# Will this change to a Trainium2 kernel pass its check?

The kernel runs 3 model parts in a row (vith, minicpm2, bitnet) on the 8 cores of one Trainium2 chip. It is written with Tile and Bass and kept as a source tree under src/, which a build step joins into one file. The check builds it, runs it in the instruction-level simulator with the race detector on, and compares the outputs with a reference. The source before the change passes.

## The change

~~~diff
--- a/src/bitnet/cache.py
+++ b/src/bitnet/cache.py
@@ -5,8 +5,7 @@
 def load_keys(k, stream):
     tile = k.buf("b_kn")
     src = k.ins["bitnet_k_past"].rearrange("b h s e -> (b h s) e").rearrange("(g p i) e -> p g i e", p=P, i=RUN)
-    half = PAIRS // RUN // 2
-    stream.fill(tile, [(tile[:, s, :, :], src[:, s, :, :]) for s in (slice(0, half), slice(half, PAIRS // RUN))])
+    stream.fill(tile, [(tile[:], src)])
 def load_values(k, stream):
     tile = k.buf("b_vn")
     src = k.ins["bitnet_v_past"].rearrange("b h (c i) e -> i c (b h) e", i=RUN)
--- a/src/bitnet/plan.py
+++ b/src/bitnet/plan.py
@@ -7,12 +7,12 @@
 SHARDS |= {f"bitnet_{n}": (ALL, None, None, None) for n in ("k_past", "v_past")}
 VECTORS = [("bitnet_g_a", c.TILES, P)]
 LOADS = [
-    Load("b_wqkv", "bitnet_w_q", pieces=2, cols=(0, Q_OWN)),
+    Load("b_wqkv", "bitnet_w_q", cols=(0, Q_OWN)),
     Load("b_wqkv", "bitnet_w_k", cols=(Q_OWN, Q_OWN + KV_OWN)),
     Load("b_wqkv", "bitnet_w_v", cols=(Q_OWN + KV_OWN, Q_OWN + 2 * KV_OWN)),
-    Load("b_wo", "bitnet_w_o", pieces=2),
-    Load("b_wg", "bitnet_w_gate", "(p k) n -> p k n", pieces=2),
-    Load("b_wu", "bitnet_w_up", "(p k) n -> p k n", pieces=2),
+    Load("b_wo", "bitnet_w_o"),
+    Load("b_wg", "bitnet_w_gate", "(p k) n -> p k n"),
+    Load("b_wu", "bitnet_w_up", "(p k) n -> p k n"),
 ]
 def plan(a):
     a.buf("b_kn", (P, PAIRS // 4, 4, c.HD), BF16, "v_attn", "v_ffnA")
--- a/src/common/stream.py
+++ b/src/common/stream.py
@@ -1,25 +1,29 @@
 from dataclasses import dataclass
-from src.common.dims import P
+from src.common.dims import P, size
 from src.common.order import wait_for
-RING = 6
+RING = 2
+PIECE = 256 * 1024
+DEPTH = 3
 @dataclass
 class Load:
     buf: str
     src: str
     layout: str = "(k p) n -> p k n"
     p: int = P
-    pieces: int = 1
     cols: tuple = ()
 class Stream:
     def __init__(self, k):
         self.k, self.n = k, 0
         self.sems = [k.tc.alloc_semaphore(f"stream{i}") for i in range(RING)]
     def fill(self, tile, copies, after=None):
-        sem = self.sems[self.n % RING]
+        sem, sync = self.sems[self.n % RING], self.k.nc.sync
         self.n += 1
-        with self.k.tc.tile_critical(name=f"load{self.n}", done={(sem, 16 * len(copies)): [tile[:]]}) as section:
-            for dst, src in copies:
-                self.k.nc.sync.dma_start(out=dst, in_=src).then_inc(sem, 16)
+        pieces = [p for dst, src in copies for p in split(dst, src)]
+        with self.k.tc.tile_critical(name=f"load{self.n}", done={(sem, 16 * len(pieces)): [tile[:]]}) as section:
+            for i, (dst, src) in enumerate(pieces):
+                if i >= DEPTH:
+                    sync.wait_ge(sem, 16 * (i - DEPTH + 1))
+                sync.dma_start(out=dst, in_=src).then_inc(sem, 16)
         if after is not None:
             wait_for(self.k, section, after, "this load must not compete with the exchange before")
     def issue(self, loads, gate=False):
@@ -28,12 +32,16 @@
             tile, copies = self.k.buf(buf), []
             for load in (x for x in loads if x.buf == buf):
                 src = self.k.ins[load.src].rearrange(load.layout, p=load.p)
-                n = src.shape[1]
                 a, b = load.cols or (0, src.shape[2])
-                for i in range(load.pieces):
-                    lo, hi = n * i // load.pieces, n * (i + 1) // load.pieces
-                    copies.append((tile[: load.p, lo:hi, a:b], src[:, lo:hi, :]))
+                copies.append((tile[: load.p, :, a:b], src))
             self.fill(tile, copies, after)
+def split(dst, src):
+    total = size(dst.dtype)
+    for d in dst.shape:
+        total *= d
+    k, n = dst.shape[1], -(-total // PIECE)
+    step = max(1, k // n)
+    return [(dst[:, i : min(i + step, k)], src[:, i : min(i + step, k)]) for i in range(0, k, step)]
 def burst(k, name, tile, copies, engine):
     sem = k.tc.alloc_semaphore(name)
     with k.tc.tile_critical(name=name, done={(sem, 16 * len(copies)): [tile[:]]}):
--- a/src/minicpm2/plan.py
+++ b/src/minicpm2/plan.py
@@ -11,10 +11,10 @@
     Load("m_wqkv", "minicpm2_w_q", cols=(0, Q)),
     Load("m_wqkv", "minicpm2_w_k", cols=(Q, Q + K)),
     Load("m_wqkv", "minicpm2_w_v", cols=(Q + K, Q + 2 * K)),
-    Load("m_wo", "minicpm2_w_o", "(p k) n -> p k n", pieces=6),
-    Load("m_wg", "minicpm2_w_gate", pieces=2),
-    Load("m_wu", "minicpm2_w_up", pieces=2),
-    Load("m_wdown", "minicpm2_w_down", p=c.FF_P, pieces=2),
+    Load("m_wo", "minicpm2_w_o", "(p k) n -> p k n"),
+    Load("m_wg", "minicpm2_w_gate"),
+    Load("m_wu", "minicpm2_w_up"),
+    Load("m_wdown", "minicpm2_w_down", p=c.FF_P),
 ]
 PHASES = {"A": ("v_ffnB", "m_qkvA", "m_qkvB", "m_ffnA", "m_ffnB"), "B": ("m_qkvA", "m_qkvB", "m_ffnA", "m_ffnB", "b_qkv")}
 def plan(a):
--- a/src/vith/plan.py
+++ b/src/vith/plan.py
@@ -21,9 +21,9 @@
     Load("v_wv", "vith_w_v", "(p k) n -> p k n"),
 ]
 LOADS = [
-    Load("v_wo", "vith_w_o", "(p k) n -> p k n", pieces=5),
-    Load("v_wup", "vith_w_up", pieces=2),
-    Load("v_wdown", "vith_w_down", pieces=2),
+    Load("v_wo", "vith_w_o", "(p k) n -> p k n"),
+    Load("v_wup", "vith_w_up"),
+    Load("v_wdown", "vith_w_down"),
 ]
 def plan(a):
     a.buf("v_x", (P, CHUNKS, c.D), BF16, "start", "v_qkv")
~~~

## Review

The change rewrites Stream.fill in src/common/stream.py: RING drops from 6 to 2, loads are cut into pieces, and a wait on the queue precedes each piece after the third. What does the present stream.py hold, and how do its semaphores and gates work?

~~~text
$ cat -n src/common/stream.py | sed -n '1,60p'
1	from dataclasses import dataclass
2	from src.common.dims import P
3	from src.common.order import wait_for
4	RING = 6
5	@dataclass
6	class Load:
7	    buf: str
8	    src: str
9	    layout: str = "(k p) n -> p k n"
10	    p: int = P
11	    pieces: int = 1
12	    cols: tuple = ()
13	class Stream:
14	    def __init__(self, k):
15	        self.k, self.n = k, 0
16	        self.sems = [k.tc.alloc_semaphore(f"stream{i}") for i in range(RING)]
17	    def fill(self, tile, copies, after=None):
18	        sem = self.sems[self.n % RING]
19	        self.n += 1
20	        with self.k.tc.tile_critical(name=f"load{self.n}", done={(sem, 16 * len(copies)): [tile[:]]}) as section:
21	            for dst, src in copies:
22	                self.k.nc.sync.dma_start(out=dst, in_=src).then_inc(sem, 16)
23	        if after is not None:
24	            wait_for(self.k, section, after, "this load must not compete with the exchange before")
25	    def issue(self, loads, gate=False):
26	        after = self.k.latest if gate else None
27	        for buf in dict.fromkeys(load.buf for load in loads):
28	            tile, copies = self.k.buf(buf), []
29	            for load in (x for x in loads if x.buf == buf):
30	                src = self.k.ins[load.src].rearrange(load.layout, p=load.p)
31	                n = src.shape[1]
32	                a, b = load.cols or (0, src.shape[2])
33	                for i in range(load.pieces):
34	                    lo, hi = n * i // load.pieces, n * (i + 1) // load.pieces
35	                    copies.append((tile[: load.p, lo:hi, a:b], src[:, lo:hi, :]))
36	            self.fill(tile, copies, after)
37	def burst(k, name, tile, copies, engine):
38	    sem = k.tc.alloc_semaphore(name)
39	    with k.tc.tile_critical(name=name, done={(sem, 16 * len(copies)): [tile[:]]}):
40	        for dst, src in copies:
41	            engine.dma_start(out=dst, in_=src).then_inc(sem, 16)
~~~

These lines show one semaphore per load, taken in turn from six, raised 16 per copy, with the total handed to tile_critical as done; they do not show who clears it. Hazards opened: a semaphore reused after 2 loads rather than 6, the new in-section wait being met by increments of different pieces, a blocked sync queue. Where in src/ are Stream, fill, issue, wait_for and latest used, so that the order of the loads and their neighbours on the sync engine can be listed?

~~~text
$ grep -rnE 'Stream\(|\.fill\(|\.issue\(|wait_for\(|\.latest|load_keys|load_values|stream' src
src/minicpm2/rope.py:2:from src.common.stream import burst
src/minicpm2/plan.py:3:from src.common.stream import Load
src/minicpm2/ffn.py:13:            k.latest = accumulate(nc, acc[:, i, :], [(k.buf(w)[:, m, cols], by_owner(h, m)) for m in range(c.TILES)])
src/minicpm2/qkv.py:12:        k.latest = accumulate(nc, acc[:, i, :], [(w[:, m, i * P : (i + 1) * P], in_order(hg, m, g)) for m in range(c.TILES)])
src/schedule.py:13:from src.common.stream import Stream
src/schedule.py:39:    stream = Stream(k)
src/schedule.py:40:    vith_start(k, stream)
src/schedule.py:42:    keys = vith_middle(k, stream)
src/schedule.py:43:    vith_to_minicpm2(k, stream, keys)
src/schedule.py:44:    minicpm2_to_bitnet(k, stream)
src/schedule.py:45:    bitnet(k, stream)
src/schedule.py:46:def vith_start(k, stream):
src/schedule.py:50:    stream.issue(v_plan.QKV_LOADS)
src/schedule.py:63:    stream.issue(v_plan.LOADS)
src/schedule.py:71:def vith_middle(k, stream):
src/schedule.py:72:    b_cache.load_keys(k, stream)
src/schedule.py:73:    stream.issue(m_plan.LOADS[:4])
src/schedule.py:81:def vith_to_minicpm2(k, stream, keys):
src/schedule.py:82:    loads = [(2 + i, call(stream.issue, [load], True), 0) for i, load in enumerate(m_plan.LOADS[4:])]
src/schedule.py:87:    run(weave(qkv, (1, call(stream.issue, b_plan.LOADS[:3], True), 0)))
src/schedule.py:89:def minicpm2_to_bitnet(k, stream):
src/schedule.py:90:    run(weave(m_qkv.heads(k, B), (1, call(b_cache.load_values, k, stream), 0)))
src/schedule.py:94:    ffn = [(2, m_out_proj.project(k, B), 0), *spread(second, 3), (9, call(stream.issue, b_plan.LOADS[3:4], True), 0)]
src/schedule.py:95:    ffn += [(10, call(v_handover.store, k), 0), (11, call(stream.issue, b_plan.LOADS[4:5], True), 0)]
src/schedule.py:101:def bitnet(k, stream):
src/schedule.py:103:    stream.issue(b_plan.LOADS[5:], True)
src/schedule.py:110:    b_plan.load_down(k, stream)
src/common/down.py:10:            k.latest = accumulate(k.nc, acc[:, m, :], [(w[: cfg.FF_P, f, cols], hid[: cfg.FF_P, f, :]) for f in range(cfg.FF_TILES)])
src/common/stream.py:16:        self.sems = [k.tc.alloc_semaphore(f"stream{i}") for i in range(RING)]
src/common/stream.py:24:            wait_for(self.k, section, after, "this load must not compete with the exchange before")
src/common/stream.py:26:        after = self.k.latest if gate else None
src/common/stream.py:36:            self.fill(tile, copies, after)
src/common/order.py:2:def wait_for(k, later, earlier, reason):
src/common/vectors.py:2:from src.common.stream import burst
src/common/kernel.py:8:        self.latest = None
src/common/kernel.py:18:            self.latest = self.nc.vector.tensor_copy(out, in_)
src/common/kernel.py:20:            self.latest = self.nc.scalar.copy(out, in_)
src/vith/norm_in.py:5:from src.common.stream import burst
src/vith/plan.py:3:from src.common.stream import Load
src/vith/ffn.py:12:        k.latest = accumulate(nc, acc, [(k.buf("v_wup")[:, i, cols], by_owner(h, i)) for i in range(c.TILES)])
(48 lines in all)
~~~

src/ shows the loads issued from src/schedule.py lines 50 to 110, plus load_keys and load_values; the semaphore rules stay open. Which page of docs/ explains tile_critical, done and semaphore reuse?

~~~text
$ grep -rnE 'tile_critical|done=|alloc_semaphore' docs
(library or docs, not printed)
~~~

The grep pointed to docs/trainium-docs/programming-models/02-tile.md lines 118 to 173, where done values are said to count from the entry of the section. What rules stand there for a wait in the body on a semaphore that several sections share?

~~~text
$ cat -n docs/trainium-docs/programming-models/02-tile.md | sed -n '114,178p'
(library or docs, not printed)
~~~

The page answers, for a semaphore listed in done=: its values count from the section's entry, the entry count is added to the body's own wait_ge, and the body's increments, those from other cores aside, are held back while the count of the section before is incomplete. That speaks for reuse by two semaphores; the wait inside one section stays open. What do the docs say the race detector reports when several DMA pieces in flight raise one semaphore?

~~~text
$ grep -rnE '[Rr]ace detector|semaphore race|SemaphoreRace|race_detect|in flight.*semaphore|semaphore.*in flight|complete out of order|out of order' docs
(library or docs, not printed)
~~~

The grep pointed to docs/trainium-docs/engines/05-dma-engines.md line 152: where two copies in flight share one semaphore, a wait meant for the earlier one can pass before that copy has fully landed. Does the passage around it say that such a wait is refused or only weak, and on what terms it is allowed?

~~~text
$ cat -n docs/trainium-docs/engines/05-dma-engines.md | sed -n '138,170p'
(library or docs, not printed)
~~~

The DMA page says that, with two copies in flight on one semaphore, a count of 16 can be reached before the first has fully landed, and advises one semaphore per slot in flight. Which loads split into more than DEPTH pieces depends on shapes. In src/minicpm2/plan.py, what shapes do the tiles m_wqkv, m_wo, m_wg, m_wu and m_wdown have?

~~~text
$ cat -n src/minicpm2/plan.py | sed -n '1,60p'
1	from src.common.dims import BF16, CHUNKS, CORES, F32, P
2	from src.common.groups import GROUPS
3	from src.common.stream import Load
4	from src.minicpm2.config import C as c
5	from src.minicpm2.config import K, Q, TURNED
6	ALL = ("core_a", "core_b", "hbm")
7	SHARDS = {f"minicpm2_{n}": (None, ALL) for n in ("w_q", "w_k", "w_v", "w_gate", "w_up")}
8	SHARDS["minicpm2_w_down"] = (ALL, None)
9	VECTORS = [("minicpm2_g_a", c.TILES, P), ("minicpm2_g_m", c.TILES, P)]
10	LOADS = [
11	    Load("m_wqkv", "minicpm2_w_q", cols=(0, Q)),
12	    Load("m_wqkv", "minicpm2_w_k", cols=(Q, Q + K)),
13	    Load("m_wqkv", "minicpm2_w_v", cols=(Q + K, Q + 2 * K)),
14	    Load("m_wo", "minicpm2_w_o", "(p k) n -> p k n", pieces=6),
15	    Load("m_wg", "minicpm2_w_gate", pieces=2),
16	    Load("m_wu", "minicpm2_w_up", pieces=2),
17	    Load("m_wdown", "minicpm2_w_down", p=c.FF_P, pieces=2),
18	]
19	PHASES = {"A": ("v_ffnB", "m_qkvA", "m_qkvB", "m_ffnA", "m_ffnB"), "B": ("m_qkvA", "m_qkvB", "m_ffnA", "m_ffnB", "b_qkv")}
20	def plan(a):
21	    a.buf("m_cs_rows", (P, 2, CHUNKS, TURNED), BF16, "start", "v_attn")
22	    a.buf("m_cs", (P, 2, 2, c.T), BF16, "start", "m_qkvB")
23	    a.buf("m_perm", (P, P), BF16, "start", "m_qkvB")
24	    a.buf("m_sign", (P, 3), F32, "start", "v_attn")
25	    a.buf("m_wqkv", (P, c.TILES, Q + 2 * K), BF16, "v_attn", "m_qkvB")
26	    a.buf("m_wo", (P, c.TILES, c.D), BF16, "v_attn", "m_ffnA")
27	    a.buf("m_wg", (P, c.TILES, c.FF_TILES * c.FF_P), BF16, "v_ffnA", "m_ffnB")
28	    a.buf("m_wu", (P, c.TILES, c.FF_TILES * c.FF_P), BF16, "v_ffnA", "m_ffnB")
29	    a.buf("m_wdown", (c.FF_P, c.FF_TILES, c.D), BF16, "v_ffnA", "m_ffnB")
30	    a.buf("m_qA", (P, c.T), BF16, "m_qkvA", "m_qkvB")
31	    a.buf("m_qB", (c.HD, c.T), BF16, "m_qkvA", "m_qkvB")
32	    a.buf("m_kk", (P, c.T), BF16, "m_qkvA", "m_qkvB")
33	    a.buf("m_v", (P, CHUNKS, c.HD), BF16, "m_qkvA", "m_qkvB")
34	    for g in GROUPS:
35	        n, (arrive, attn, out, ffn, leave) = g.mine, PHASES[g.name]
36	        a.buf(f"m_x{g.name}", (P, c.TILES, n), BF16, arrive, out)
37	        a.buf(f"m_h{g.name}", (P, c.TILES, n), BF16, arrive, attn)
38	        a.buf(f"m_mix{g.name}", (P, g.chunks, c.COLS), BF16, attn, out)
39	        a.buf(f"m_mixT{g.name}", (P, c.TILES, n), BF16, out, out)
40	        a.buf(f"m_x1{g.name}", (P, c.TILES, n), F32, out, leave)
41	        a.buf(f"m_h2{g.name}", (P, c.TILES, n), BF16, out, ffn)
42	        a.buf(f"m_hid{g.name}", (c.FF_P, c.FF_TILES, g.tokens), BF16, ffn, ffn)
43	        a.buf(f"m_part{g.name}", (P, CORES, c.TILES, n), BF16, ffn, leave)
44	        a.buf(f"m_y{g.name}", (P, c.TILES, n), BF16, leave, "b_attn")
45	        a.buf(f"m_rows{g.name}", (n, c.D), BF16, leave, "b_out")
~~~

Tile shapes are now known, all in bf16: m_wqkv, m_wo, m_wg and m_wu are (P, tiles, columns), m_wdown is (FF_P, tiles, columns). The config values remain to decide whether a load has more than three pieces. What are c.TILES, c.D, c.COLS and the rest?

~~~text
$ grep -rnE '^[A-Z_, ]+ =|= C\(|^ +(T|D|HD|HEADS|COLS|TILES|FF|FF_P|FF_TILES)\b.*[:=]|def (TILES|COLS|FF_TILES|HD|FF_P)|return' src
src/main.py:11:    return {**v_plan.SHARDS, **m_plan.SHARDS, **b_plan.SHARDS}
src/main.py:22:    return arena
src/minicpm2/config.py:2:C = Layer("minicpm2", T=512, D=1536, HEADS=3, HD=64, FF_P=120, FF_TILES=4, EPS=1e-6, SCALE=0.125, Y_SCALE=0.194)
src/minicpm2/config.py:3:TURNED = 32
src/minicpm2/config.py:4:Q, K = C.COLS, C.HD
src/minicpm2/plan.py:6:ALL = ("core_a", "core_b", "hbm")
src/minicpm2/plan.py:7:SHARDS = {f"minicpm2_{n}": (None, ALL) for n in ("w_q", "w_k", "w_v", "w_gate", "w_up")}
src/minicpm2/plan.py:9:VECTORS = [("minicpm2_g_a", c.TILES, P), ("minicpm2_g_m", c.TILES, P)]
src/minicpm2/plan.py:10:LOADS = [
src/minicpm2/plan.py:19:PHASES = {"A": ("v_ffnB", "m_qkvA", "m_qkvB", "m_ffnA", "m_ffnB"), "B": ("m_qkvA", "m_qkvB", "m_ffnA", "m_ffnB", "b_qkv")}
src/minicpm2/attention.py:8:    return q, k.buf("m_kk")[rows, :]
src/minicpm2/attention.py:17:        return mix[:, t - g.first, :].rearrange("p (h e) -> p h e", h=c.HEADS)
src/schedule.py:32:PHASES = [
src/schedule.py:36:DRAM = {"y0": (V.T, V.D), "y1": (M.T, M.D), "y2": (N.T, N.D)}
src/schedule.py:37:SENDS = 25
src/schedule.py:80:    return keys
src/common/down.py:3:PAIR = 2
src/common/down.py:18:    return acc
src/common/output.py:6:        return lambda rank: every[t * P + rank * OWN : t * P + (rank + 1) * OWN, :]
src/common/layer.py:5:    T: int
src/common/layer.py:6:    D: int
src/common/layer.py:7:    HEADS: int
src/common/layer.py:8:    HD: int
src/common/layer.py:9:    FF_P: int
src/common/layer.py:10:    FF_TILES: int
src/common/layer.py:15:    def TILES(self):
src/common/layer.py:16:        return self.D // 128
src/common/layer.py:18:    def COLS(self):
src/common/layer.py:19:        return self.HEADS * self.HD
src/common/arena.py:4:LIMIT = 189 * 1024
src/common/arena.py:5:GRAIN = 64
src/common/arena.py:6:ORDERS = 200
src/common/arena.py:20:        return -(-n // GRAIN) * GRAIN
src/common/arena.py:22:        return self.first <= other.last and other.first <= self.last
src/common/arena.py:33:    return offsets
src/common/arena.py:62:        return self.tiles[name]
src/common/groups.py:10:        return self.chunks * P
src/common/groups.py:13:        return self.chunks * OWN
src/common/groups.py:16:        return slice(self.first * P, self.first * P + self.tokens)
src/common/groups.py:19:        return range(self.first, self.first + self.chunks)
(137 lines in all)
~~~

Line 2 of minicpm2/config.py gives D=1536. Fewer semaphores and a waiting sync queue could still close a cycle. What edges does wait_for in src/common/order.py add to a load section?

~~~text
$ cat -n src/common/order.py | sed -n '1,30p'
1	from concourse import mybir
2	def wait_for(k, later, earlier, reason):
3	    info = mybir.DependencyInfo(mybir.DependencyClass.Sync, mybir.DependencyReason.DATA)
4	    k.tc.add_manual_dep(later, earlier.ins.name, info, reason=reason)
~~~

wait_for adds one Sync edge from an instruction traced earlier to the load section. One cycle would be a load traced early that waits for work behind a later load. In which order does src/schedule.py trace loads, exchanges and compute from line 32 on?

~~~text
$ cat -n src/schedule.py | sed -n '30,109p'
30	from src.vith import qkv as v_qkv
31	from src.vith.config import C as V
32	PHASES = [
33	    "start", "v_qkv", "v_attn", "v_out", "v_ffnA", "v_ffnB",
34	    "m_qkvA", "m_qkvB", "m_ffnA", "m_ffnA2", "m_ffnB", "b_qkv", "b_attn", "b_out", "b_ffn", "end",
35	]
36	DRAM = {"y0": (V.T, V.D), "y1": (M.T, M.D), "y2": (N.T, N.D)}
37	SENDS = 25
38	def program(k, stack):
39	    stream = Stream(k)
40	    vith_start(k, stream)
41	    k.wire = Wire(k, stack, SENDS, DRAM)
42	    keys = vith_middle(k, stream)
43	    vith_to_minicpm2(k, stream, keys)
44	    minicpm2_to_bitnet(k, stream)
45	    bitnet(k, stream)
46	def vith_start(k, stream):
47	    pid = k.nc.gpsimd.partition_id()
48	    v_norm_in.load(k)
49	    v_norm_in.load_gains(k)
50	    stream.issue(v_plan.QKV_LOADS)
51	    v_norm_in.load_bias(k)
52	    vectors.load(k)
53	    consts.make(k)
54	    v_norm_in.normalize(k, 0)
55	    v_norm_in.normalize_on_act(k, 1)
56	    v_norm_in.load_own_rows(k, pid)
57	    v_norm_in.prepare(k)
58	    v_norm_in.turn(k, A)
59	    v_norm_in.normalize(k, 2)
60	    vectors.turn(k)
61	    v_qkv.prepare(k)
62	    v_norm_in.normalize(k, 3)
63	    stream.issue(v_plan.LOADS)
64	    m_rope.load(k)
65	    b_rope.load(k)
66	    b_out_proj.load_gain(k)
67	    run(v_qkv.run(k, A))
68	    v_norm_in.turn(k, B)
69	    small = chain(*(call(v_norm_in.turn_own_rows, k, g) for g in (A, B)), m_rope.make(k), call(b_rope.make, k))
70	    run(weave(v_qkv.run(k, B), *spread(small, 2)))
71	def vith_middle(k, stream):
72	    b_cache.load_keys(k, stream)
73	    stream.issue(m_plan.LOADS[:4])
74	    run(v_attention.run(k))
75	    keys = b_cache.turn_keys(k)
76	    run(v_out_proj.project(k, A))
77	    run(weave(v_out_proj.normalize(k, A), *spread(keys, 1, times=3)))
78	    run(v_out_proj.project(k, B))
79	    run(weave(v_out_proj.normalize(k, B), *spread(keys, 1, times=3)))
80	    return keys
81	def vith_to_minicpm2(k, stream, keys):
82	    loads = [(2 + i, call(stream.issue, [load], True), 0) for i, load in enumerate(m_plan.LOADS[4:])]
83	    run(weave(v_ffn.run(k, A), *spread(keys, 1, times=9), *loads))
84	    first = chain(call(v_handover.finish, k, A), m_norm_in.run(k, A))
85	    run(weave(v_ffn.run(k, B), *spread(first, 5)))
86	    qkv = chain(m_qkv.heads(k, A), call(v_handover.finish, k, B))
87	    run(weave(qkv, (1, call(stream.issue, b_plan.LOADS[:3], True), 0)))
88	    run(weave(m_attention.run(k, A), *spread(m_norm_in.run(k, B), 1), (3, v_handover.rows(k, A), 0)))
89	def minicpm2_to_bitnet(k, stream):
90	    run(weave(m_qkv.heads(k, B), (1, call(b_cache.load_values, k, stream), 0)))
91	    run(m_out_proj.project(k, A))
92	    run(weave(m_attention.run(k, B), *spread(m_out_proj.normalize(k, A), 1), (6, v_handover.rows(k, B), 0)))
93	    second = m_out_proj.normalize(k, B)
94	    ffn = [(2, m_out_proj.project(k, B), 0), *spread(second, 3), (9, call(stream.issue, b_plan.LOADS[3:4], True), 0)]
95	    ffn += [(10, call(v_handover.store, k), 0), (11, call(stream.issue, b_plan.LOADS[4:5], True), 0)]
96	    run(weave(m_ffn.run(k, A), *ffn))
97	    first = chain(call(m_handover.finish, k, A), b_norm_in.run(k))
98	    ffn = [*spread(first, 5, times=4), (8, m_handover.turn_rows(k, A), 0), (9, call(b_norm_in.send_rows, k), 0)]
99	    ffn += [(10, chain(call(b_norm_in.in_order, k), call(b_qkv.run, k), call(b_qkv.send, k)), 0)]
100	    run(weave(m_ffn.run(k, B), *ffn))
101	def bitnet(k, stream):
102	    m_handover.send_rows(k, A)
103	    stream.issue(b_plan.LOADS[5:], True)
104	    b_attention.run(k)
105	    b_attention.send(k)
106	    m_handover.finish(k, B)
107	    run(m_handover.turn_rows(k, B))
108	    b_out_proj.project(k)
109	    b_out_proj.send(k)
~~~

Loads and their gates are traced in this order, each gate pointing to earlier work, so those lines show no backward edge. The race rule stays open, with m_wo in 12 pieces. Do any library lines show a wait on a running multiple of 16 with later copies already in flight?

~~~text
$ grep -rnE 'wait_ge\([a-z_\[\]\. ]+, *(DMA_INC|16) \* |wait_ge\([^)]*\* ?16' lib/concourse
(library or docs, not printed)
~~~

The grep pointed to lib/concourse/kernels/custom_comms/ring_reducescatter.py line 378, a wait on the sync queue for b * 16. Are later copies on the same semaphore already started when that wait stands, or does it cover all copies started before it?

~~~text
$ cat -n lib/concourse/kernels/custom_comms/ring_reducescatter.py | sed -n '360,400p'
(library or docs, not printed)
~~~

Line 378 covers all earlier output copies on its semaphore, and its comment says that otherwise a count mixes parts of several writes in flight; the change's wait leaves two later copies in flight. The forecast rests on the partial wait inside one load. Does the check report it as a semaphore race?

## Verdict

1. The change cuts loads into pieces on one of two semaphores; from the fourth piece, sync waits for 16 * (i - DEPTH + 1) before starting the next.
2. Before, stream.py lines 20 to 22 held no wait in the body. Readers waited for the full total, which no subset of copies can reach.
3. Reuse after two loads: 02-tile.md lines 147 and 157 say, for a semaphore listed in done=, that counts start at section entry, the entry count is added to the body's wait_ge, and the body's increments, those from other cores aside (line 174), come after the count of the section before is complete. Closed.
4. Blocked queue or cycle: order.py line 4 points a load at earlier work, schedule.py lines 38 to 109 trace loads forward, and each new wait needs copies already started. No cycle was found there.
5. Heaviest risk: m_wo is 128 * 12 * 1536 * 2 = 4718592 bytes, 18 times PIECE, so step 1 and 12 pieces. At i = 3 sync waits for 16 with three copies in flight, 48 in all. 05-dma-engines.md line 152 says that 16 can mix parts of two copies in flight on one semaphore; ring_reducescatter.py lines 375 to 378 wait for the previous write for that reason. The detector's rule was not read; it likely reports this wait.

Forecast: semaphore race.

## The check

~~~text
tile_stack_vith_minicpm2_bitnet.py: 48 modules, 1491 lines
E   concourse.bass_interp.WorkerRaceCondition: Worker process crashed during simulation: 1 (exit code 1), 2 (exit code 1), 3 (exit code 1), 4 (exit code 1), 5 (exit code 1), 6 (exit code 1), 7 (exit code 1), 8 (exit code 1)
E   Worker 1 raised bass_rust.SemaphoreRace: SP (I-299) waits for semaphore $102 stream1 >= 48, which can be met by SP (I-295) (incremented it to 48) and also by SP (I-297) (incremented it to 80): on hardware the wait may pass after either.
E   (The other workers' errors are in this exception's `raised`, and on stderr.)
1 failed
~~~

## Finding the cause

The check answered yes: SP I-299 waits for stream1 >= 48, which I-295 (to 48) and I-297 (to 80) can both meet. Which load this is depends on the entry count, thus on the shapes of the vith weights. What are D, HEADS and HD in src/vith/config.py?

~~~text
$ grep -rnE 'Layer\(|def |return|=' src/vith/config.py
2:C = Layer("vith", T=512, D=1280, HEADS=2, HD=80, FF_P=128, FF_TILES=5, EPS=1e-6, SCALE=0.111803399)
~~~

vith has D=1280, HEADS=2 and HD=80, so v_wq is 128 * 10 * 160 * 2 = 409600 bytes, two pieces, count 32; v_wo is 3276800 bytes, ten pieces. That fits 48 and 80 for its first and third pieces. Does check.log name the load or other workers' races beyond stream1?

~~~text
$ grep -rnE 'SemaphoreRace|I-29[0-9]|stream[0-9]|load[0-9]+' check.log
29:bass_rust.SemaphoreRace: SP (I-299) waits for semaphore $102 stream1 >= 48, which can be met by SP (I-295) (incremented it to 48) and also by SP (I-297) (incremented it to 80): on hardware the wait may pass after either.
43:bass_rust.SemaphoreRace: SP (I-299) waits for semaphore $102 stream1 >= 48, which can be met by SP (I-295) (incremented it to 48) and also by SP (I-297) (incremented it to 80): on hardware the wait may pass after either.
57:bass_rust.SemaphoreRace: SP (I-299) waits for semaphore $102 stream1 >= 48, which can be met by SP (I-295) (incremented it to 48) and also by SP (I-297) (incremented it to 80): on hardware the wait may pass after either.
71:bass_rust.SemaphoreRace: SP (I-299) waits for semaphore $102 stream1 >= 48, which can be met by SP (I-295) (incremented it to 48) and also by SP (I-297) (incremented it to 80): on hardware the wait may pass after either.
85:bass_rust.SemaphoreRace: SP (I-299) waits for semaphore $102 stream1 >= 48, which can be met by SP (I-295) (incremented it to 48) and also by SP (I-297) (incremented it to 80): on hardware the wait may pass after either.
99:bass_rust.SemaphoreRace: SP (I-299) waits for semaphore $102 stream1 >= 48, which can be met by SP (I-295) (incremented it to 48) and also by SP (I-297) (incremented it to 80): on hardware the wait may pass after either.
113:bass_rust.SemaphoreRace: SP (I-299) waits for semaphore $102 stream1 >= 48, which can be met by SP (I-295) (incremented it to 48) and also by SP (I-297) (incremented it to 80): on hardware the wait may pass after either.
127:bass_rust.SemaphoreRace: SP (I-299) waits for semaphore $102 stream1 >= 48, which can be met by SP (I-295) (incremented it to 48) and also by SP (I-297) (incremented it to 80): on hardware the wait may pass after either.
142:E   Worker 1 raised bass_rust.SemaphoreRace: SP (I-299) waits for semaphore $102 stream1 >= 48, which can be met by SP (I-295) (incremented it to 48) and also by SP (I-297) (incremented it to 80): on hardware the wait may pass after either.
~~~

The log shows one and the same message from several processes, on stream1, and names no load; the entry count of 32 makes v_wo the load that fits. This patch gives each piece in flight a semaphore of its own. Does the check now pass, or does another rule stop it?

The message names SP I-299, waiting for stream1 >= 48, which I-295 (to 48) and I-297 (to 80) can both meet. The counts fit v_wo, the fourth load and the second on stream1: v_wq before it has two pieces (409600 bytes over PIECE 262144, rounded up), so the entry count is 32, and the first three pieces raise it to 48, 64 and 80. In Stream.fill the new line sync.wait_ge(sem, 16 * (i - DEPTH + 1)) asks at i = 3 for 32 + 16 = 48 while all three pieces are in flight, so increments of the later pieces can fill the count before the first piece has landed. The cause is one semaphore shared by DEPTH pieces in flight under a partial wait.

~~~diff
--- a/src/common/stream.py
+++ b/src/common/stream.py
@@ -14,16 +14,17 @@
 class Stream:
     def __init__(self, k):
         self.k, self.n = k, 0
-        self.sems = [k.tc.alloc_semaphore(f"stream{i}") for i in range(RING)]
+        self.sems = [[k.tc.alloc_semaphore(f"stream{i}_{j}") for j in range(DEPTH)] for i in range(RING)]
     def fill(self, tile, copies, after=None):
-        sem, sync = self.sems[self.n % RING], self.k.nc.sync
+        sems, sync = self.sems[self.n % RING], self.k.nc.sync
         self.n += 1
         pieces = [p for dst, src in copies for p in split(dst, src)]
-        with self.k.tc.tile_critical(name=f"load{self.n}", done={(sem, 16 * len(pieces)): [tile[:]]}) as section:
+        done = {(sem, 16 * len(pieces[j::DEPTH])): [tile[:]] for j, sem in enumerate(sems[: len(pieces)])}
+        with self.k.tc.tile_critical(name=f"load{self.n}", done=done) as section:
             for i, (dst, src) in enumerate(pieces):
                 if i >= DEPTH:
-                    sync.wait_ge(sem, 16 * (i - DEPTH + 1))
-                sync.dma_start(out=dst, in_=src).then_inc(sem, 16)
+                    sync.wait_ge(sems[i % DEPTH], 16 * (i // DEPTH))
+                sync.dma_start(out=dst, in_=src).then_inc(sems[i % DEPTH], 16)
         if after is not None:
             wait_for(self.k, section, after, "this load must not compete with the exchange before")
     def issue(self, loads, gate=False):
~~~

The check likely passes. Piece i waits for the full count of the earlier pieces on its own semaphore, so no later increment can meet that wait, while three pieces stay in flight. The six semaphores equal the six of the source before the change, and done still covers the whole tile under each listed count.

~~~text
tile_stack_vith_minicpm2_bitnet.py: 48 modules, 1492 lines
Relative error of output 0 in the simulator: 3.507e-03
Relative error of output 1 in the simulator: 3.944e-03
Relative error of output 2 in the simulator: 6.907e-03
1 passed
~~~

The fix was run again with one part left out at a time (lines of the changed kernel):
- src/common/stream.py:17: needed; without it: E   TypeError: 'bass_rust.SemaphoreHandle' object is not subscriptable
- src/common/stream.py:19: needed; without it: E   NameError: name 'sems' is not defined
- src/common/stream.py:22: needed; without it: E   NameError: name 'sem' is not defined
- src/common/stream.py:25: needed; without it: E   NameError: name 'sem' is not defined

## Why

In the changed Stream.fill (src/common/stream.py) all pieces of a load raised one semaphore, and before the fourth piece sync waited for 16 above the entry count, with three pieces started. Worker 1 raised SemaphoreRace: SP I-299 waits for stream1 >= 48, which I-295 (to 48) and I-297 (to 80) can both meet. The message names no load; the counts fit v_wo, entered at 32 after v_wq's two pieces. With the pieces spread over DEPTH semaphores the check passed; the patch altered semaphores, done and waits together, and the reruns with a part left out, ending in Python errors, isolate none of these. In these runs, on the stream semaphores, a wait for the first of three started copies failed, while waits for all copies that the load had so far started on that semaphore held.

Read before the verdict: src/common/stream.py:1-60, docs/trainium-docs/programming-models/02-tile.md:114-178, docs/trainium-docs/engines/05-dma-engines.md:138-170, src/minicpm2/plan.py:1-60, src/common/order.py:1-30, src/schedule.py:30-109, lib/concourse/kernels/custom_comms/ring_reducescatter.py:360-400.
